# Will this change to a Trainium2 kernel pass its check?

The kernel runs 3 model parts in a row (qwen306, citri, f5) on the 8 cores of one Trainium2 chip. It is written with Tile and Bass and kept as a source tree under src/, which a build step joins into one file. The check builds it, runs it in the instruction-level simulator with the race detector on, and compares the outputs with a reference. The source before the change passes.

## The change

~~~diff
--- a/src/citri/config.py
+++ b/src/citri/config.py
@@ -8,6 +8,6 @@
 POSITIONS = 640
 EPS = 1e-6
 AHEAD = (3, 7)
-WARM = {"halo": 7, "gelu": 8, "pool": (2, 4), "gate": (5, 6)}
+WARM = {"halo": 7, "gelu": 8, "pool": (2, 4), "gate": (0, 6)}
 EDGE = 52
 
--- a/src/citri/plan.py
+++ b/src/citri/plan.py
@@ -24,8 +24,8 @@
     "g16": (20928, [P, 6], BF16),
     "cx0": (51648, [P, 3, 88], BF16),
     "cx1": (52192, [P, 3, 88], BF16),
-    "cy0": (52736, [P, 3, 88], BF16),
-    "cy1": (22880, [P, 3, 88], BF16),
+    "cy0": (53760, [P, 3, 88], BF16),
+    "cy1": (54304, [P, 3, 88], BF16),
     "part": (20992, [P, 6], F32),
     "parts": (21024, [P, 8, 6], F32),
     "pool": (21216, [P, 6], F32),
--- a/src/f5/plan.py
+++ b/src/f5/plan.py
@@ -12,7 +12,7 @@
     "th": (16128, [P, 8], F32),
     "sc16": (16160, [P, 8], BF16),
     "modS": (58944, [P, 6], F32),
-    "mod": (58976, [P, 48], F32),
+    "mod": (16192, [P, 48], F32),
     "mod1": (59168, [P, 16], F32),
     "mb": (59232, [P, 16], F32),
     "bias": (59296, [P, 3], F32),
--- a/src/schedule.py
+++ b/src/schedule.py
@@ -50,23 +50,23 @@
         halo.gather(k, x, 2)
 def citri(k):
     t, f = k.t, k.f
-    with exchange(k, t["parts"][:]) as x:
+    mod = (f["mod"][:].rearrange("p (r f) -> p r f", r=8), f["modS"][:], "R p f -> S p R f")
+    with exchange(k, t["parts"][:], mod[0], sems=2) as x:
         block(k, 0)
         sums(k, x)
+        x.all_gather(mod, sem=1)
     gate(k, 0, "fup3")
-    mod = (f["mod"][:].rearrange("p (r f) -> p r f", r=8), f["modS"][:], "R p f -> S p R f")
     entry = [(f["hA"][:].rearrange("p r k t -> p r (k t)"), f["hS"][:].rearrange("p k t -> p (k t)"), "R p f -> S p R f"), (f["rsA"][:], f["rsS"][:], "R p f -> S p R f")]
     y0 = qwen_output.rows(k, 64, 128)
-    with exchange(k, t["parts"][:], *(out for out, _, _ in (mod, *entry)), *(out[:, 1:] for out, _ in y0), sems=5) as x:
-        x.all_gather(mod, sem=1)
+    with exchange(k, t["parts"][:], *(out for out, _, _ in entry), *(out[:, 1:] for out, _ in y0), sems=4) as x:
         block(k, 1)
         sums(k, x)
-        x.to_zero(y0, sem=4)
+        x.to_zero(y0, sem=3)
         gate(k, 1, None, lambda s: setup.prepare(k, s), lambda s, i, ready: setup.mean(k, s, i, ready))
         f5_attention.centre(k)
-        x.gather_each(entry[0], sem=2)
+        x.gather_each(entry[0], sem=1)
         f5_attention.norm(k)
-        x.gather_each(entry[1], sem=3, wait=True)
+        x.gather_each(entry[1], sem=2, wait=True)
         citri_output.own_rows(k)
 def f5(k):
     f, rows = k.f, (citri_output.rows(k), qwen_output.rows(k, 0, 64))
~~~

## Review

The change moves cy0, cy1 and mod to new SBUF offsets, gathers mod one exchange earlier and alters one WARM tuple. What order of phases does src/schedule.py set, and what lies between the exchanges in the function citri that the change edits?

~~~text
$ cat -n src/schedule.py | sed -n '1,80p'
1	from src.citri import output as citri_output
2	from src.citri import halo
3	from src.citri import plan as cplan
4	from src.citri.gate import gate
5	from src.citri.mix import block, sums
6	from src.common.arena import KEEP
7	from src.common.exchange import exchange
8	from src.common.kit import ACT, DVE, SP
9	from src.f5 import attention as f5_attention
10	from src.f5 import mlp as f5_mlp
11	from src.f5 import output as f5_output
12	from src.f5 import plan as fplan
13	from src.f5 import setup
14	from src.f5.config import PARTS
15	from src.qwen306 import mlp as qmlp
16	from src.qwen306 import output as qwen_output
17	from src.qwen306 import plan as qplan
18	from src.qwen306.attention import Woven
19	from src.qwen306.oproj import own_x
20	from src.qwen306.start import start, vectors
21	def plans(k):
22	    plan = k.arena.plan
23	    k.q = plan(qplan.TABLE, "q") | plan(qplan.IN_RING, "q", 0)
24	    k.t = plan(cplan.TABLE, "c") | plan(cplan.IN_RING, "c", 0)
25	    k.f = plan(fplan.TABLE, "f") | plan(fplan.KEPT, "f", KEEP)
26	    k.stream.plan(qplan.loads(k.ins))
27	    k.stream.plan(cplan.loads(k.ins), cplan.ELSEWHERE)
28	    k.stream.plan(fplan.loads(k.ins))
29	def run(k):
30	    plans(k)
31	    qwen(k)
32	    citri(k)
33	    f5(k)
34	def qwen(k):
35	    q = k.q
36	    start(k)
37	    k.rank(SP, ACT)
38	    own_x(k)
39	    k.stream.fill("up2")
40	    vectors(k)
41	    with exchange(k, q["mixRB"][:], q["mixRA"][:], sems=2) as x:
42	        Woven(k).run("cup00")
43	        for sem, half in enumerate("BA"):
44	            x.all_to_all([tuple(q[f"mix{side}{half}"][:].rearrange("p r h t -> p r (h t)") for side in "RS")], "R p S f -> S p R f", sem=sem)
45	    k.rank(DVE)
46	    qmlp.own_pass(k)
47	    with exchange(k, q["partR0"][:], q["partR1"][:], k.t["eA"][:], sems=3) as x:
48	        qmlp.partner_pass(k, x)
49	        qmlp.finish(k, "fwo0")
50	        halo.gather(k, x, 2)
51	def citri(k):
52	    t, f = k.t, k.f
53	    with exchange(k, t["parts"][:]) as x:
54	        block(k, 0)
55	        sums(k, x)
56	    gate(k, 0, "fup3")
57	    mod = (f["mod"][:].rearrange("p (r f) -> p r f", r=8), f["modS"][:], "R p f -> S p R f")
58	    entry = [(f["hA"][:].rearrange("p r k t -> p r (k t)"), f["hS"][:].rearrange("p k t -> p (k t)"), "R p f -> S p R f"), (f["rsA"][:], f["rsS"][:], "R p f -> S p R f")]
59	    y0 = qwen_output.rows(k, 64, 128)
60	    with exchange(k, t["parts"][:], *(out for out, _, _ in (mod, *entry)), *(out[:, 1:] for out, _ in y0), sems=5) as x:
61	        x.all_gather(mod, sem=1)
62	        block(k, 1)
63	        sums(k, x)
64	        x.to_zero(y0, sem=4)
65	        gate(k, 1, None, lambda s: setup.prepare(k, s), lambda s, i, ready: setup.mean(k, s, i, ready))
66	        f5_attention.centre(k)
67	        x.gather_each(entry[0], sem=2)
68	        f5_attention.norm(k)
69	        x.gather_each(entry[1], sem=3, wait=True)
70	        citri_output.own_rows(k)
71	def f5(k):
72	    f, rows = k.f, (citri_output.rows(k), qwen_output.rows(k, 0, 64))
73	    with exchange(k, f["mA"][:], *(out[:, 1:] for move in rows for out, _ in move), sems=4) as x:
74	        x.to_zero(*rows, sem=1, after=3)
75	        f5_attention.qkv(k)
76	        qwen_output.store(k, "B")
77	        citri_output.store(k)
78	        f5_attention.attention(k)
79	        x.all_to_all([(f["mA"][:], f["mS"][:])], "R p S t -> S p R t")
80	    parts = [(f[f"y2all{i}"][:], f[f"y2all{i}"][:, 0]) for i in range(PARTS)]
~~~

By the diff of the schedule, mod is now gathered after sums of block 0, with semaphore 1 of the earlier exchange. How does src/common/exchange.py send, count semaphores, and wait?

~~~text
$ cat -n src/common/exchange.py | sed -n '1,57p'
1	from contextlib import contextmanager
2	from concourse import mybir
3	from concourse.replica_groups import CoreAddress, get_dma_mask_from_physical, logical_to_physical_core_id
4	ALL = [list(range(8))]
5	@contextmanager
6	def exchange(k, *outs, stream=None, sems=1):
7	    with k.tc.collective(replica_groups=ALL, shared_outs=list(outs), sems=sems, stream=stream, alternate_barrier_sems=True) as cc:
8	        yield Group(k, cc)
9	class Group:
10	    def __init__(self, k, cc):
11	        self.k, self.cc = k, cc
12	    def all_to_all(self, pairs, pattern, sem=0):
13	        inc = sum(self.cc.remote_dma_broadcast_einops(out, src, remote_sem=self.cc.sems[sem], rearrange=pattern) for out, src in pairs)
14	        self.cc.wait_inc(self.cc.sems[sem], inc, acquire=[out for out, _ in pairs])
15	    def all_gather(self, *moves, sem=0):
16	        inc = sum(self.cc.remote_dma_broadcast_einops(out, src, remote_sem=self.cc.sems[sem], repeat=pattern) for out, src, pattern in moves)
17	        self.cc.wait_inc(self.cc.sems[sem], inc, acquire=[out for out, _, _ in moves])
18	    def gather_each(self, *moves, sem=0, wait=False):
19	        for got, (out, src, pattern) in zip(self.cc.sems[sem:], moves):
20	            inc = self.cc.remote_dma_broadcast_einops(out, src, remote_sem=got, repeat=pattern)
21	            self.cc.wait_inc(got, inc, acquire=[out], block_collective=wait and out is moves[-1][0])
22	    def arms(self):
23	        for arm in self.k.tc.SwitchCoreId([mybir.EngineType.Pool]):
24	            rank, me = arm.logical % 8, arm.pa.phys
25	            def route(to, frm=me, arm=arm, rank=rank):
26	                phys = logical_to_physical_core_id(arm.logical - rank + to, arm.node_id_4)
27	                at = CoreAddress.from_physical(phys)
28	                return dict(pid=at.pnc, routing_id=at.rid, dma_engine_mask=get_dma_mask_from_physical(frm, phys))
29	            yield arm, rank, route
30	    def to_partner(self, *moves):
31	        for _, rank, route in self.arms():
32	            way = route(rank ^ 1)
33	            for sem, (out, src) in zip(self.cc.sems, moves):
34	                self.cc.remote_dma(out, src, remote_sem=sem, **way)
35	            got = way["dma_engine_mask"].bit_count()
36	        for sem, (out, _) in zip(self.cc.sems, moves):
37	            self.cc.wait_inc(sem, got, acquire=[out])
38	    def enter_zero(self, *outs):
39	        for _, rank, _ in self.arms():
40	            if not rank:
41	                self.cc.wait_entry_barrier(synchronizes=list(outs))
42	    def to_zero(self, *moves, sem=0, after=None, entered=False):
43	        for arm, rank, route in self.arms():
44	            if not rank and not entered:
45	                self.cc.wait_entry_barrier(synchronizes=[out[:, 1:] for move in moves for out, _ in move])
46	            for got, move in zip(self.cc.sems[sem:], moves):
47	                if rank:
48	                    way = route(0)
49	                    sent = {} if after is None else dict(local_sem=self.cc.sems[after])
50	                    for out, src in move:
51	                        self.cc.remote_dma(out[:, rank], src, remote_sem=got, **way, **sent)
52	                    if sent:
53	                        self.cc.wait_inc(sent["local_sem"], len(move) * way["dma_engine_mask"].bit_count(), acquire_for_writing=[src for _, src in move], block_collective=True)
54	                else:
55	                    peers = [logical_to_physical_core_id(arm.logical + r, arm.node_id_4) for r in range(1, 8)]
56	                    inc = sum(route(0, frm=p)["dma_engine_mask"].bit_count() for p in peers)
57	                    self.cc.wait_inc(got, inc * len(move), acquire=[out[:, 1:] for out, _ in move])
~~~

Which offsets and sizes does src/f5/plan.py give to mod, modS and the tiles around offset 16192?

~~~text
$ cat -n src/f5/plan.py | sed -n '1,62p'
1	from src.common.arena import BF16, F32, P
2	from src.f5.config import PARTS, WIDE
3	KEPT = {
4	    "turn": (5504, [P, P], BF16),
5	    "cosT": (6144, [P, 512], BF16),
6	    "sinT": (7168, [P, 512], BF16),
7	}
8	TABLE = {
9	    "cnat": (74240, [P, 2, 4, 32], BF16),
10	    "c32": (66048, [32, 2, 512], BF16),
11	    "spread": (68096, [32, P], BF16),
12	    "th": (16128, [P, 8], F32),
13	    "sc16": (16160, [P, 8], BF16),
14	    "modS": (58944, [P, 6], F32),
15	    "mod": (58976, [P, 48], F32),
16	    "mod1": (59168, [P, 16], F32),
17	    "mb": (59232, [P, 16], F32),
18	    "bias": (59296, [P, 3], F32),
19	    "rs": (59328, [P, 1], F32),
20	    "sh16": (59360, [P, 8], BF16),
21	    "wt": (59392, [P, 384], F32),
22	    "xb": (0, [P, 8, 64], F32),
23	    "cen": (2048, [P, 8, 64], F32),
24	    "nrm": (4096, [P, 8, 64], F32),
25	    "sq": (6144, [P, 8, 64], BF16),
26	    "hS": (7168, [P, 6, 64], BF16),
27	    "rsS": (7936, [P, 64], F32),
28	    "rsA": (2048, [P, 8, 64], F32),
29	    "hA": (22880, [P, 8, 6, 64], BF16),
30	    "qn": (36864, [P, 3, 512], F32),
31	    "qb": (16384, [P, 3, 512], BF16),
32	    "t1": (59392, [P, 2, 512], BF16),
33	    "t2": (61440, [P, 2, 512], BF16),
34	    "qkT": (63488, [P, 2, 512], BF16),
35	    "V": (65536, [P, 4, 2, 66], BF16),
36	    "dg": (70912, [P, 64], F32),
37	    "row": (20480, [P, 2, 128], BF16),
38	    "mix": (20992, [P, 2, 128], BF16),
39	    "peak": (21504, [P, 8], BF16),
40	    "rinv": (21536, [P, 8], F32),
41	    "probT": (24576, [P, 2, 1024], BF16),
42	    "mS": (28800, [P, 8, 64], BF16),
43	    "mA": (29824, [P, 8, 64], BF16),
44	    "x2": (30848, [P, 8, 64], F32),
45	    "h2": (61440, [P, 8, 66], BF16),
46	    "bup": (60928, [P, 16], F32),
47	    "hid": (67840, [P, 16, 64], BF16),
48	    "y2T": (69888, [P, 8, 64], BF16),
49	    "x16": (71168, [P, 8, 64], BF16),
50	    **{f"y2all{i}": (36864 + 4096 * i, [64, 8, WIDE], BF16) for i in range(PARTS)},
51	}
52	def loads(ins):
53	    def cut(k, a=0, b=None):
54	        return lambda t: t[:].rearrange("p (k n) -> p k n", k=k)[:, :, a:b]
55	    def rows(w):
56	        return w.rearrange("(k p) n -> p k n", p=P)
57	    out = [(f"fmod{j}", 3072, [(cut(4), rows(ins["f5_w_mod"][512 * j : 512 * (j + 1), :]))]) for j in range(2)]
58	    out.append(("fqkv", 3072, [(cut(8, 128 * j, 128 * (j + 1)), rows(ins[f"f5_w_{n}"])) for j, n in enumerate("qkv")]))
59	    out += [(f"fwo{j}", 4096, [(cut(4), rows(ins["f5_w_o"][512 * j : 512 * (j + 1), :]))]) for j in range(2)]
60	    out += [(f"fup{j}", 4096, [(cut(8), rows(ins["f5_w_up"][:, 512 * j : 512 * (j + 1)]))]) for j in range(4)]
61	    out += [(f"fdown{j}", 4096, [(cut(4), rows(ins["f5_w_down"][512 * j : 512 * (j + 1), :]))]) for j in range(4)]
62	    return out
~~~

Which offsets and sizes does src/citri/plan.py give to cy0, cy1, cx0, cx1 and to whatever lies at 16192, 52736, 53760 and 54304?

~~~text
$ cat -n src/citri/plan.py | sed -n '1,57p'
1	from src.citri.config import EDGE
2	from src.common.arena import BF16, F32, P, WORK
3	TABLE = {
4	    "dg0": (53760, [P, 30, 128], BF16),
5	    "dg1": (61440, [P, 30, 128], BF16),
6	    "xc0": (4096, [P, 6, 96], BF16),
7	    **{f"y16{g}": (5248 + 576 * g, [P, 3, 96], BF16) for g in range(2)},
8	    "eS": (6400, [P, 2, EDGE], BF16),
9	    "eA": (49152, [P, 12, 2, EDGE], BF16),
10	    "pre0": (8576, [P, 4, 92], F32),
11	    "cen": (10784, [P, 6, 92], F32),
12	    "sq": (35328, [P, 6, 128], BF16),
13	    "pre1": (14112, [P, 4, 92], F32),
14	    "bias": (15616, [P, 12], F32),
15	    "mean": (15680, [P, 92], F32),
16	    "rstd": (10048, [P, 92], F32),
17	    "h": (70080, [P, 6, 94], BF16),
18	    "hid": (71264, [P, 12, 94], BF16),
19	    "yb": (16384, [P, 6, 92], F32),
20	    "x1": (18592, [P, 6, 92], F32),
21	    "lsb": (16064, [P, 2, 6], F32),
22	    "sums": (20800, [P, 12, 2], F32),
23	    "g1": (20896, [P, 6], F32),
24	    "g16": (20928, [P, 6], BF16),
25	    "cx0": (51648, [P, 3, 88], BF16),
26	    "cx1": (52192, [P, 3, 88], BF16),
27	    "cy0": (52736, [P, 3, 88], BF16),
28	    "cy1": (22880, [P, 3, 88], BF16),
29	    "part": (20992, [P, 6], F32),
30	    "parts": (21024, [P, 8, 6], F32),
31	    "pool": (21216, [P, 6], F32),
32	    "pool16": (21248, [P, 6], BF16),
33	    "z16": (21280, [P, 1], BF16),
34	    "gate": (21312, [P, 6], F32),
35	    "lsh": (21344, [P, 2, 6], F32),
36	    "rs": (21408, [P, 1], F32),
37	    "diag": (21440, [P, 92], F32),
38	    "y1T": (21824, [P, 6, 88], BF16),
39	}
40	IN_RING = {"y1all": (33024, [P, 8, 768], BF16)}
41	ELSEWHERE = {"cup12": WORK + 36864, "cdown10": WORK + 43008}
42	def loads(ins):
43	    def cut(k):
44	        return lambda t: t[:, 0:3072].rearrange("p (k n) -> p k n", k=k)
45	    def rows(w):
46	        return w.rearrange("(k p) n -> p k n", p=P)
47	    out = []
48	    for b in (0, 1):
49	        for j in range(3):
50	            out.append((f"cup{b}{j}", 3072, [(cut(6), rows(ins[f"citri_w_up{b}"][:, 512 * j : 512 * (j + 1)]))]))
51	        for j in range(3):
52	            out.append((f"cdown{b}{j}", 3072, [(cut(4), rows(ins[f"citri_w_down{b}"][512 * j : 512 * (j + 1), :]))]))
53	        out.append((f"cse{b}", 1344, [
54	            (lambda t: t[:, 0:576].rearrange("p (k n) -> p k n", k=6), rows(ins[f"citri_w_sq{b}"])),
55	            (lambda t: t[0:96, 576:1344], ins[f"citri_w_ex{b}"][:, :]),
56	        ]))
57	    return out
~~~

The exchange file showed that all_gather sends and at once registers a wait on the given semaphore with acquire on the target. The plan files put dg0 at 53760 (30*128*2 = 7680 bytes, to 61440), which covers new cy0, new cy1 and modS. When does src/citri/mix.py write and read dg0?

~~~text
$ cat -n src/citri/mix.py | sed -n '1,80p'
1	from concourse import mybir
2	from src.common.mm import blocks, chain, cols
3	from src.common.norm import rstd_diagonal, spread
4	from src.common.order import Section
5	from src.common.warm import warm
6	from src.citri.config import A_AT, AHEAD, B_AT, C, COLS, CT, EPS, HT, TAPS, WARM
7	from src.citri.halo import blank_outside, own_columns
8	from src.f5 import setup as f5
9	ALU, ACT, AX = mybir.AluOpType, mybir.ActivationFunctionType, mybir.AxisListType
10	BACK = 1024.0 / C
11	def diagonals(k, s, b, part):
12	    for i in range(10 * part, 10 * part + 10):
13	        m = s.dve(k.nc.vector.tensor_scalar(out=k.t[f"dg{b}"][:, i, :], in0=k.consts.ident[:], scalar1=k.consts.col(f"taps{b}", i), scalar2=None, op0=ALU.mult))
14	    s.ends_at(m, k.t[f"dg{b}"], k.consts.cols[1], k.consts.ident)
15	def sums(k, x):
16	    x.all_gather((k.t["parts"][:], k.t["part"][:], "R p f -> S p R f"))
17	def y_of(k, b, i):
18	    return cols(k.arena.bank(0), i, COLS[b]) if i < 3 else k.arena.bank((1, 5, 4)[i - 3])[:, 0 : COLS[b]]
19	def three(bank, n):
20	    return bank[:, 0 : 3 * n].rearrange("p (k n) -> p k n", k=3)
21	def conv(k, s, b, bank, x, g):
22	    n, dg = COLS[b], k.t[f"dg{b}"]
23	    for i in range(3 * g, 3 * g + 3):
24	        m = chain(s, cols(k.arena.bank(bank), i % 3, n), [(dg[:, j * CT + i, :], x(i)[:, j : j + n]) for j in range(TAPS)])
25	    return s.pe(m)
26	def layer_scale(k, s):
27	    nc, t, c = k.nc, k.t, k.consts
28	    for b in (0, 1):
29	        m = s.dve(nc.vector.tensor_scalar(out=t["lsh"][:, b, :], in0=c.span(f"ls{b}"), scalar1=0.5, scalar2=None, op0=ALU.mult))
30	    s.dve.need(m)
31	    for b in (0, 1):
32	        m = s.dve(nc.vector.tensor_tensor(out=t["lsb"][:, b, :], in0=t["lsh"][:, b, :], in1=c.span(f"b_down{b}"), op=ALU.mult))
33	    s.ends_at(m, t["lsh"], t["lsb"])
34	def last_column(k, s, b):
35	    n = COLS[b]
36	    m = s.dve(k.nc.vector.tensor_copy(k.t["h"][:, :, n : n + 1], k.consts.span(f"b_a{b}").unsqueeze(2)))
37	    s.ends_at(m, k.t["h"])
38	    return m
39	def centred(k, s):
40	    nc, t, c, ar, n = k.nc, k.t, k.consts, k.arena, COLS[0]
41	    xc, tap = t["xc0"], c.where["taps0"][1]
42	    own = own_columns(k, s)
43	    warm(k, s, WARM["halo"], 4)
44	    s.pe.need(own)
45	    wide = lambda i: c.cols16[:, tap + i : tap + i + 1].to_broadcast([128, 128])
46	    m = chain(s, ar.bank(2)[:, 0:n], [(wide(j * CT + i), xc[:, i, j : j + n]) for i in range(CT) for j in range(TAPS)])
47	    s.act.need(s.pe(m))
48	    m = s.act(nc.scalar.activation(t["mean"][:, 0:n], ar.bank(2)[:, 0:n], ACT.Copy, scale=-1.0 / C))
49	    s.dve.need(m)
50	    last_column(k, s, 0)
51	    for g in range(2):
52	        done = conv(k, s, 0, g, lambda i: xc[:, i, :], g)
53	        s.dve.need(done)
54	        cen = s.dve(nc.vector.tensor_tensor(out=t["cen"][:, 3 * g : 3 * g + 3, 0:n], in0=three(ar.bank(g), n), in1=t["mean"][:, 0:n].unsqueeze(1).to_broadcast([128, 3, n]), op=ALU.add))
55	        yield cen
56	    s.ends_at(done, t["dg0"], c.cols16)
57	    s.ends_at(cen, ar.psum[0], t["mean"])
58	def joined(k, s):
59	    nc, t, n = k.nc, k.t, COLS[1]
60	    for g in range(2):
61	        bank = three(k.arena.bank(AHEAD[g]), n)
62	        for i in range(3 * g, 3 * g + 3):
63	            m = s.dve(nc.vector.scalar_tensor_tensor(out=t["cen"][:, i, 0:n], in0=bank[:, i % 3, :], scalar=t["g1"][:, i : i + 1], in1=t[f"cx{g}"][:, i % 3, :], op0=ALU.mult, op1=ALU.add))
64	        cen = t["cen"][:, 3 * g : 3 * g + 3, 0:n]
65	        s.dve.need(m)
66	        m = s.dve(nc.vector.scalar_tensor_tensor(out=cen, in0=k.arena.bank(0)[:, 0:n].unsqueeze(1).to_broadcast([128, 3, n]), scalar=-BACK, in1=cen, op0=ALU.mult, op1=ALU.add))
67	        yield m
68	    s.ends_at(m, t["cx0"], t["cx1"], k.arena.psum[0])
69	def block(k, b):
70	    nc, t, c, ar = k.nc, k.t, k.consts, k.arena
71	    n = COLS[b]
72	    part = lambda name, g: t[name][:, 3 * g : 3 * g + 3, 0:n]
73	    with Section(k, f"citri_mix{b}") as s:
74	        if b == 0:
75	            layer_scale(k, s)
76	            cond = f5.silu_cond(k, s)
77	        sq, h = [], []
78	        gain = c.span(f"g_a{b}").unsqueeze(2)
79	        for g, cen in enumerate(joined(k, s) if b else centred(k, s)):
80	            s.act.need(cen)
~~~

Where does the gate use cy and the two callbacks of block 1?

~~~text
$ cat -n src/citri/gate.py | sed -n '1,80p'
1	from concourse import mybir
2	from src.citri.mix import conv, last_column, three
3	from src.common.mm import chain, cols
4	from src.common.order import Section
5	from src.common.warm import warm
6	from src.citri.config import AHEAD, COLS, CT, POSITIONS, WARM
7	ALU, ACT, AX = mybir.AluOpType, mybir.ActivationFunctionType, mybir.AxisListType
8	class Ahead:
9	    def __init__(self, k, s):
10	        self.k, self.s, self.acc, self.got = k, s, k.arena.bank(0)[:, 0 : COLS[1]], []
11	    def conv(self, g):
12	        k, s = self.k, self.s
13	        done = conv(k, s, 1, AHEAD[g], lambda i: k.t[f"y16{g}"][:, i % 3, :], g)
14	        s.act.need(done)
15	        self.got.append(s.act(k.nc.scalar.copy(k.t[f"cy{g}"][:], three(k.arena.bank(AHEAD[g]), COLS[1]))))
16	        s.ends_at(self.got[g], k.arena.psum[AHEAD[g] // 2])
17	        s.ends_at(done, k.t[f"y16{g}"])
18	        return done
19	    def mean(self):
20	        for name, first in (("cx", True), ("cy", False)):
21	            for i in range(CT):
22	                self.s.pe.need(None if first else self.got[i // 3])
23	                self.k.nc.tensor.matmul(self.acc, self.k.consts.ones[:], self.k.t[f"{name}{i // 3}"][:, i % 3, :], start=first and i == 0, stop=False)
24	    def gated(self, ready):
25	        s, t = self.s, self.k.t
26	        s.pe.need(ready)
27	        for i in range(CT):
28	            m = self.k.nc.tensor.matmul(self.acc, t["g16"][:, i : i + 1].to_broadcast([128, 128]), t[f"cy{i // 3}"][:, i % 3, :], start=False, stop=i == CT - 1)
29	        s.ends_at(s.pe(m), self.k.arena.psum[0], *(t[x] for x in ("cx0", "cx1", "cy0", "cy1", "g16", "dg1")), self.k.consts.ones)
30	def gate(k, b, fill, during=None, behind=None):
31	    nc, t, c, ar = k.nc, k.t, k.consts, k.arena
32	    n = COLS[b]
33	    with Section(k, f"citri_gate{b}") as s:
34	        if b:
35	            during(s)
36	            x, yb, rest = t["x1"][:, :, 2 : 2 + n], t["yb"][:, :, 0:n], t["cen"][:, :, 0:n]
37	            ready = s.dve(nc.vector.tensor_tensor(out=rest, in0=yb, in1=x, op=ALU.add))
38	        else:
39	            last_column(k, s, 1)
40	            ahead = Ahead(k, s)
41	            s.sp.need(ahead.conv(0))
42	            k.stream.pump(s, fill)
43	        warm(k, s, WARM["pool"][b], 6)
44	        total = m = s.dve(nc.vector.tensor_reduce(out=t["pool"][:], in_=t["parts"][:].rearrange("p r f -> p f r"), axis=AX.X, op=ALU.add))
45	        s.dve.need(m)
46	        m = s.dve(nc.vector.scalar_tensor_tensor(out=t["pool16"][:], in0=t["pool"][:], scalar=1.0 / POSITIONS, in1=c.span(f"b_down{b}"), op0=ALU.mult, op1=ALU.add))
47	        w, _ = k.stream.use(s, f"cse{b}")
48	        s.pe.need(m)
49	        z = ar.bank(4)[0:96, 16:17]
50	        s.dve.need(s.pe(chain(s, z, [(cols(w.t, i, 96), t["pool16"][:, i : i + 1]) for i in range(CT)])))
51	        m = s.dve(nc.vector.tensor_scalar(out=t["z16"][0:96, :], in0=z, scalar1=c.col(f"b_sq{b}")[0:96, :], scalar2=0.0, op0=ALU.add, op1=ALU.max))
52	        if b == 0:
53	            ahead.conv(1)
54	        s.pe.need(m)
55	        gate, at = ar.bank(4)[:, 24:30], c.where[f"b_ex{b}"][1]
56	        nc.tensor.matmul(gate, c.ident[:], c.cols16[:, at : at + CT], start=True, stop=False)
57	        for i in range(CT):
58	            m = nc.tensor.matmul(gate[:, i : i + 1], w.t[0:96, 576 + 128 * i : 704 + 128 * i], t["z16"][0:96, :], start=False, stop=i == CT - 1)
59	        last = s.pe(m)
60	        if b == 0:
61	            ahead.mean()
62	        warm(k, s, WARM["gate"][b], 6)
63	        s.act.need(last)
64	        ex = s.act(nc.scalar.activation(t["gate"][:], gate, ACT.Tanh, scale=0.5))
65	        s.dve.need(ex)
66	        if b:
67	            s.dve.need(ready)
68	            for i in range(CT):
69	                m = s.dve(nc.vector.scalar_tensor_tensor(out=t["y1T"][:, i, :], in0=yb[:, i, :], scalar=t["gate"][:, i : i + 1], in1=rest[:, i, :], op0=ALU.mult, op1=ALU.add))
70	                behind(s, i, m)
71	            s.ends_at(m, t["y1T"], t["x1"], t["yb"], t["cen"])
72	        else:
73	            m = s.dve(nc.vector.tensor_scalar(out=t["g1"][:], in0=t["gate"][:], scalar1=1.0, scalar2=None, op0=ALU.add))
74	            s.ends_at(m, t["g1"])
75	            s.act.need(ex)
76	            ahead.gated(s.act(nc.scalar.activation(t["g16"][:], t["gate"][:], ACT.Copy, scale=2.0**-10)))
77	        k.stream.free(s, f"cse{b}", last)
78	        s.ends_at(ex, ar.psum[2])
79	        s.ends_at(last, c.cols16, c.ident)
80	        s.ends_at(m, *(t[x] for x in ("pool", "pool16", "z16", "gate")), c.cols[1], c.cols[2])
~~~

Where is modS written, and where is mod read?

~~~text
$ cat -n src/f5/setup.py | sed -n '1,80p'
1	from concourse import mybir
2	from src.common.mm import blocks, chain, cols, turn_blocks
3	from src.f5.config import GATE_A, GATE_M, KT, SCALE, SCALE_A, SCALE_M, SHIFT_A
4	ALU, ACT = mybir.AluOpType, mybir.ActivationFunctionType
5	def load(k, s):
6	    for j, n in enumerate(("f5_cos", "f5_sin")):
7	        m = s.dma(k.loads[2], k.f["cnat"][:, j], k.ins[n].rearrange("(i p) f -> p i f", p=128))
8	    s.ends_at(m, k.f["cnat"])
9	def tables(k, s):
10	    nc, f, ar = k.nc, k.f, k.arena
11	    a = s.pool(nc.gpsimd.memset(f["turn"][:], 0.0))
12	    b = s.pool(nc.gpsimd.memset(f["spread"][:], 0.0))
13	    s.pool.need(a, b)
14	    for odd, fill in ((1, 1.0), (0, -1.0)):
15	        half = f["turn"][:].rearrange("p (i e) -> p i e", e=2)[:, :, odd]
16	        turn = s.pool(nc.gpsimd.affine_select(out=half, in_=half, pattern=[[-2, 64]], compare_op=ALU.not_equal, fill=fill, base=odd - 1, channel_multiplier=1))
17	    wide = f["spread"][:].rearrange("p (h i e) -> p h i e", h=2, e=2)
18	    spread = s.pool(nc.gpsimd.affine_select(out=wide, in_=wide, pattern=[[0, 2], [-1, 32], [0, 2]], compare_op=ALU.not_equal, fill=1.0, base=0, channel_multiplier=1))
19	    s.dve.need(s.pe(turn_blocks(s, ar.bank16(7), [f["cnat"][:, j, i, :] for j in range(2) for i in range(4)])))
20	    m = s.dve(nc.vector.tensor_copy(f["c32"][:].rearrange("p j n -> p (j n)"), ar.bank16(7)[0:32, :]))
21	    for j, n in enumerate(("cosT", "sinT")):
22	        yield
23	        s.pe.need(m, spread)
24	        s.dve.need(s.pe(nc.tensor.matmul(ar.bank(7), f["spread"][:], f["c32"][:, j, :], start=True, stop=True)))
25	        m = s.dve(nc.vector.tensor_copy(f[n][:], ar.bank(7)))
26	    s.ends_at(turn, f["turn"])
27	    s.ends_at(m, f["spread"], f["cnat"], f["c32"], f["cosT"], f["sinT"], ar.psum[3])
28	def silu_cond(k, s):
29	    nc, f, cond = k.nc, k.f, k.consts.span("f5_cond")
30	    m = s.act(nc.scalar.activation(f["th"][:], cond, ACT.Tanh, scale=0.5))
31	    s.dve.need(m)
32	    m = s.dve(nc.vector.scalar_tensor_tensor(out=f["th"][:], in0=f["th"][:], scalar=1.0, in1=cond, op0=ALU.add, op1=ALU.mult))
33	    s.dve.need(m)
34	    m = s.dve(nc.vector.tensor_scalar(out=f["sc16"][:], in0=f["th"][:], scalar1=0.5, scalar2=None, op0=ALU.mult))
35	    s.ends_at(m, f["th"], f["sc16"], k.consts.cols[2])
36	    return m
37	def modulate(k, s, acc, ready):
38	    f = k.f
39	    s.pe.need(ready)
40	    w = [k.stream.use(s, f"fmod{j}") for j in range(2)]
41	    s.pe.need(*[loaded for _, loaded in w])
42	    for i in range(6):
43	        m = chain(s, acc[:, i : i + 1], [(cols(blocks(w[kk // 4][0].t, 4)[:, kk % 4, :], i), f["sc16"][:, kk : kk + 1]) for kk in range(KT)])
44	    last = s.pe(m)
45	    for j in range(2):
46	        k.stream.free(s, f"fmod{j}", last)
47	    s.ends_at(last, f["sc16"])
48	    return last
49	def keep(k, s, acc, done):
50	    s.dve.need(done)
51	    m = s.dve(k.nc.vector.tensor_tensor(out=k.f["modS"][:], in0=acc, in1=k.consts.span("f5_b_mod"), op=ALU.add))
52	    s.ends_at(m, k.f["modS"], k.consts.cols[2])
53	    return m
54	def derived(k, s):
55	    nc, f, c = k.nc, k.f, k.consts
56	    for j, (scale, gate, bias) in enumerate(((SCALE_A, GATE_A, "f5_b_o"), (SCALE_M, GATE_M, "f5_b_down"))):
57	        nc.vector.tensor_scalar(out=f["mod1"][:, 8 * j : 8 * j + 8], in0=f["mod"][:, 8 * scale : 8 * scale + 8], scalar1=1.0, scalar2=None, op0=ALU.add)
58	        m = s.dve(nc.vector.tensor_tensor(out=f["mb"][:, 8 * j : 8 * j + 8], in0=f["mod"][:, 8 * gate : 8 * gate + 8], in1=c.span(bias), op=ALU.mult))
59	    s.ends_at(m, f["mod"], f["mod1"], f["mb"], c.cols[2])
60	    return m
61	def prepare(k, s):
62	    nc, f, c = k.nc, k.f, k.consts
63	    item, loaded = k.stream.use(s, "fqkv")
64	    w, acc = blocks(item.t, KT), k.arena.bank(3)
65	    sh = s.dve(nc.vector.tensor_copy(f["sh16"][:], f["mod"][:, 8 * SHIFT_A : 8 * SHIFT_A + 8]))
66	    s.pe.need(loaded, sh)
67	    for j in range(3):
68	        m = chain(s, acc[:, j : j + 1], [(cols(w[:, kk, :], j), f["sh16"][:, kk : kk + 1]) for kk in range(KT)])
69	    shifted = s.pe(m)
70	    s.dve.need(derived(k, s), shifted)
71	    for j, (n, scale) in enumerate((("q", 1.0), ("k", SCALE), ("v", 1.0))):
72	        m = s.dve(nc.vector.tensor_scalar(out=f["bias"][:, j : j + 1], in0=acc[:, j : j + 1], scalar1=c.col(f"f5_b_{n}"), scalar2=scale, op0=ALU.add, op1=ALU.mult))
73	    s.ends_at(m, f["bias"], k.arena.psum[1], c.cols[2])
74	    s.ends_at(shifted, f["sh16"], item.t)
75	def scale_weights(k, s):
76	    nc, f, m = k.nc, k.f, None
77	    item = k.stream.use(s, "fqkv")[0]
78	    w, gain = blocks(item.t, KT), lambda i: f["mod1"][:, i : i + 1]
79	    for i in range(6):
80	        if i < 2:
~~~

Those lines answered most of it: dg0 is read by conv of block 0 and ends at line 56, cy is written at gate.py line 15 and ends at line 29, keep writes modS at line 51 of setup.py, prepare and derived read mod. Hazards named: (a) cy over dg0, (b) mod at 16192 over tiles of other tables, (c) semaphores of the exchange, (d) wait order in the queues. How does src/common/order.py derive order between overlapping tiles?

~~~text
$ cat -n src/common/order.py | sed -n '1,45p'
1	from typing import NamedTuple
2	class Mark(NamedTuple):
3	    lane: object
4	    n: int
5	class Lane:
6	    def __init__(self, engine, sem):
7	        self.engine, self.sem, self.n, self.seen = engine, sem, 0, {}
8	    def __call__(self, inst):
9	        inst.then_inc(self.sem, 1)
10	        self.n += 1
11	        return Mark(self, self.n)
12	    def need(self, *marks):
13	        for m in marks:
14	            if m is not None and self.seen.get(m.lane, 0) < m.n:
15	                self.engine.wait_ge(m.lane.sem, m.n)
16	                self.seen[m.lane] = m.n
17	class Section:
18	    def __init__(self, kit, name):
19	        self.kit, self.name, nc = kit, name, kit.nc
20	        self.pe = Lane(nc.tensor, kit.sems["pe"])
21	        self.act = Lane(nc.scalar, kit.sems["act"])
22	        self.dve = Lane(nc.vector, kit.sems["dve"])
23	        self.pool = Lane(nc.gpsimd, kit.sems["pool"])
24	        self.sp = Lane(nc.sync, kit.sems["sp"])
25	        self.dmas, self.ends, self.done = {}, {}, {}
26	    def __enter__(self):
27	        self.guard = self.kit.tc.tile_critical(name=self.name, done=self.done)
28	        self.guard.__enter__()
29	        return self
30	    def dma(self, sem, out, in_, engine=None):
31	        lane = self.dmas.setdefault(id(sem), Lane(None, sem))
32	        (engine or self.kit.nc.sync).dma_start(out=out, in_=in_).then_inc(sem, 16)
33	        lane.n += 16
34	        return Mark(lane, lane.n)
35	    def ends_at(self, mark, *tensors):
36	        for t in tensors:
37	            self.ends[id(t)] = (t, mark)
38	    def __exit__(self, *exc):
39	        if exc[0] is None:
40	            for t, mark in self.ends.values():
41	                self.done.setdefault((mark.lane.sem, mark.n), []).append(t[:])
42	            for lane in (self.pe, self.act, self.dve, self.pool, self.sp, *self.dmas.values()):
43	                if lane.n:
44	                    self.done.setdefault((lane.sem, lane.n), [])
45	        return self.guard.__exit__(*exc)
~~~

Which qwen306 tiles in src/qwen306/plan.py lie over offset 16192 to 16384 or over 53760 to 54832?

~~~text
$ cat -n src/qwen306/plan.py | sed -n '1,63p'
1	from src.common.arena import BF16, F32, P
2	from src.qwen306.config import GROUPS, PIECES
3	QKV = (("q", 0, 256), ("k", 256, 128), ("v", 384, 128))
4	TABLE = {
5	    **{f"xin{i}": (2048 * i, [P, 1024], BF16) for i in range(8)},
6	    "xT": (66048, [P, 4, 8, 128], BF16),
7	    "ropeA": (20480, [P, 8, 2, 128], BF16),
8	    "ropeB": (24576, [P, 8, 2, 128], BF16),
9	    "cos": (32768, [P, 8, 64], BF16),
10	    "sin": (33792, [P, 8, 64], BF16),
11	    "gain": (35840, [P, 256], BF16),
12	    "ga16": (36352, [P, 8], BF16),
13	    "ga": (36384, [P, 8], F32),
14	    "qk": (36864, [P, 2, 384], BF16),
15	    "t1": (38400, [P, 2, 384], BF16),
16	    "t2": (39936, [P, 2, 384], BF16),
17	    "rop": (41472, [P, 2, 384], BF16),
18	    "junkx0": (43008, [P, 1024], BF16),
19	    "junkx1": (16384, [P, 1024], BF16),
20	    "junk": (28672, [P, 2, 384], BF16),
21	    "stat": (45056, [P, 128], F32),
22	    "qkT": (45568, [P, 3, 1024], BF16),
23	    "V": (30208, [P, 8, 130], BF16),
24	    "mix": (34816, [P, 2, 256], BF16),
25	    "peak": (36416, [P, 16], F32),
26	    "rinv": (36480, [P, 16], F32),
27	    **{f"prob{i}": (4096 * i, [P, 2, 1024], BF16) for i in range(2)},
28	    "probT": (8192, [P, 2, 2048], BF16),
29	    "wsq": (53760, [P, 2048], BF16),
30	    "wsk": (64000, [P, 1024], BF16),
31	    "wsv": (18432, [P, 1024], BF16),
32	    **{f"mix{side}{half}": (at, [P, 8, 2, 64], BF16)
33	       for side, half, at in (("S", "A", 53760), ("S", "B", 55808), ("R", "A", 57856), ("R", "B", 59904))},
34	    "xo": (61952, [P, 1024], BF16),
35	    "xoT": (64000, [P, 8, 128], BF16),
36	    "x2T": (0, [P, 8, 128], F32),
37	    "sqT": (16384, [P, 8, 128], BF16),
38	    "h2T": (18432, [P, 8, 128], BF16),
39	    "hidO": (20480, [P, 12, 128], BF16),
40	    "hidP": (23552, [P, 12, 128], BF16),
41	    "h2P": (8576, [P, 8, 128], BF16),
42	    "h2S": (14720, [P, 8, 128], BF16),
43	    **{f"part{side}{i}": (at + 3072 * i, [P, (6, 2)[i], 128], F32) for side, at in (("S", 10624), ("R", 70144)) for i in range(2)},
44	    "sil": (26624, [P, 2, 512], F32),
45	    "rb": (30720, [P, 128], F32),
46	    "y0T": (31232, [P, 8, 128], BF16),
47	    "y0n": (33280, [P, 1024], BF16),
48	}
49	IN_RING = {f"y0all{i}": (at, [P, 8, c1 - c0], BF16) for i, (at, (c0, c1)) in enumerate(zip((54528, 60672, 122112), PIECES))}
50	def loads(ins):
51	    def cut(k):
52	        return lambda t: t[:].rearrange("p (k n) -> p k n", k=k)
53	    def rows(w):
54	        return w.rearrange("(k p) n -> p k n", p=P)
55	    out = [(f"w{w}", 8 * n, [(cut(8), ins[f"qwen306_w_{w}"].rearrange("(p k) n -> p k n", k=8))]) for w, _, n in QKV]
56	    for j in range(4):
57	        out.append((f"wo{j}", 4096, [(cut(4), rows(ins["qwen306_w_o"][512 * j : 512 * (j + 1), :]))]))
58	    for j in range(GROUPS):
59	        for w in ("gate", "up"):
60	            out.append((f"{w}{j}", 4096, [(cut(8), rows(ins[f"qwen306_w_{w}"][:, 512 * j : 512 * (j + 1)]))]))
61	    for j in range(GROUPS):
62	        out.append((f"down{j}", 4096, [(cut(4), rows(ins["qwen306_w_down"][512 * j : 512 * (j + 1), :]))]))
63	    return out
~~~

Answers: order.py gives Tile the marks of ends_at per section and the last count of each lane used. In qwen306/plan.py, h2S at 14720 (8*128*2 = 2048, to 16768) covers mod at 16192, as do probT and xin7, which both end at 16384; h2S and hA's freed overlap with old cy1 weigh most. Where does the library define collective, its barriers and wait_inc?

~~~text
$ grep -rnE 'alternate_barrier_sems|def collective|def wait_entry_barrier|block_collective|def wait_inc|shared_outs|acquire_for_writing' lib/concourse
(library or docs, not printed)
~~~

The grep pointed to lib/concourse/tile.py line 607 on for the collective's rules. What do the lines of tile.py say on sources and on the entry barrier?

~~~text
$ cat -n lib/concourse/tile.py | sed -n '592,671p'
(library or docs, not printed)
~~~

tile.py said that a send without local_sem gets a completion that Tile tracks, and that a ready signal waits, among other things, until arrivals already declared have come in, both for its own slots and for the slots of the collective before it under the same token, leaving out what that collective settled. This look follows hazard (b) at h2S (14720 to 16768, over mod at 16192). Where does own_pass send h2S?

~~~text
$ cat -n src/qwen306/mlp.py | sed -n '60,132p'
60	            tile(bank, c0, c0, 0, early)
61	    for g, (bank, c0, c1) in enumerate(groups):
62	        for m8 in range(c0, c1):
63	            m = tile(bank, m8, c0, early if m8 == c0 else 0)
64	        last = s.pe(m)
65	        each(g, last)
66	    return last
67	def own_pass(k):
68	    nc, q, ar = k.nc, k.q, k.arena
69	    with exchange(k, q["h2P"][:]) as x:
70	        with Section(k, "qwen_own") as s:
71	            h, rest = oproj(k, s)
72	            k.stream.pump(s, "cdown10")
73	            def late():
74	                r = rest()
75	                s.dve.need(r, h[1])
76	                for b in (0, 4):
77	                    m = s.dve(nc.vector.tensor_tensor(out=q["h2S"][:, b : b + 4, :], in0=q["h2T"][:, b : b + 4, :], in1=q["rb"][:].unsqueeze(1).to_broadcast([128, 4, 128]), op=ALU.mult))
78	                s.ends_at(m, q["h2S"], ar.psum[2])
79	                return r
80	            last, prod = gate_up(k, s, q["h2T"], q["hidO"], [h[kk // 4] for kk in range(KT)], False, f5_tables(k, s), late)
81	            s.ends_at(last, q["h2T"])
82	            s.ends_at(prod[-1], q["hidO"])
83	            blank_edges(k, s)
84	        x.to_partner((q["h2P"][:], q["h2S"][:]))
85	def partner_pass(k, x):
86	    nc, q, ar = k.nc, k.q, k.arena
87	    with Section(k, "qwen_partner") as s:
88	        last, prod = gate_up(k, s, q["h2P"], q["hidP"], [None] * KT, True)
89	        k.stream.pump(s, "cse1")
90	        s.ends_at(last, q["h2P"])
91	        groups = (4, 0, 4), (5, 4, 6), (1, 6, 8)
92	        def keep(g, mark):
93	            bank, c0, c1 = groups[g]
94	            s.act.need(mark)
95	            part, at = (q["partS0"], c0) if g < 2 else (q["partS1"], 0)
96	            m = s.act(nc.scalar.copy(flat(part[:, at : at + c1 - c0, :]), ar.bank(bank)[:, 0 : 128 * (c1 - c0)]))
97	            s.ends_at(m, part, ar.psum[bank // 2])
98	        last = down(k, s, q["hidP"], prod, groups, keep)
99	        s.ends_at(last, q["hidP"], *(k.stream.items[f"down{j}"].t for j in range(GROUPS)))
100	    x.to_partner(*((q[f"partR{i}"][:], q[f"partS{i}"][:]) for i in range(2)))
101	def finish(k, fill):
102	    nc, q, ar = k.nc, k.q, k.arena
103	    groups = (6, 0, 4), (7, 4, 6), (3, 6, 8)
104	    with Section(k, "qwen_down") as s:
105	        y, whole = [], []
106	        for i, (c0, c1) in enumerate(((0, 6), (6, 8))):
107	            whole.append(s.dve(nc.vector.tensor_tensor(out=flat(q["x2T"][:, c0:c1, :]), in0=flat(q["x2T"][:, c0:c1, :]), in1=flat(q[f"partR{i}"][:]), op=ALU.add)))
108	            s.ends_at(whole[i], q[f"partR{i}"])
109	        def output(g, mark):
110	            bank, c0, c1 = groups[g]
111	            acc = ar.bank(bank)[:, 0 : 128 * (c1 - c0)]
112	            s.dve.need(mark, whole[g // 2])
113	            if g < 2:
114	                edges(k, s, acc.rearrange("p (k n) -> p k n", n=128), q["x2T"], c0, c1)
115	            y.append(s.dve(nc.vector.tensor_tensor(out=flat(q["y0T"][:, c0:c1, :]), in0=acc, in1=flat(q["x2T"][:, c0:c1, :]), op=ALU.add)))
116	            s.ends_at(y[-1], ar.psum[bank // 2])
117	        last = down(k, s, q["hidO"], [None] * GROUPS, groups, output)
118	        s.sp.need(y[-1])
119	        k.stream.pump(s, fill)
120	        for j in range(GROUPS):
121	            k.stream.free(s, f"down{j}", last)
122	        for kk in range(KT):
123	            s.pe.need(y[(kk > 3) + (kk > 5)])
124	            m = turn_blocks(s, cols(ar.bank16(0), kk), [q["y0T"][:, kk, :]])
125	        turned = s.pe(m)
126	        s.act.need(turned)
127	        out = s.act(nc.scalar.copy(q["y0n"][:], ar.bank16(0)))
128	        nc.scalar.preload_act_table(ACT.Gelu_apprx_tanh)
129	        s.ends_at(last, q["hidO"])
130	        s.ends_at(y[-1], q["x2T"])
131	        s.ends_at(turned, q["y0T"], k.consts.ident)
132	        s.ends_at(out, q["y0n"], ar.psum[0])
~~~

mlp.py lines 69 to 84 send h2S through to_partner without a local_sem. The lines by which the ready signal waits for a target's earlier local users were not reached, so that point stays open, though existing targets such as parts depend on it too. Of the hazards named, the slot indices closed on lines that were read. Does the changed kernel pass the check?

## Verdict

1. The change gathers mod in the exchange of block 0, moves mod to 16192 (192 bytes, to 16384), moves cy0 and cy1 to 53760 and 54304, and sets the first gate warm to 0.
2. cy: dg0 covers both new places. mix.py line 56 ends dg0 in the block 0 section; gate.py line 15 writes cy in the next section, line 29 ends it. cy1 ends at 54832, below modS at 58944.
3. mod: in the citri and f5 tables sc16 ends at 16176, and yb and qb begin at 16384. The qwen tile h2S (14720 to 16768) covers mod, but is sent by mlp.py line 84, without local_sem, two exchanges earlier, so Tile tracks that completion.
4. Slots: parts 0 and mod 1, then parts 0, hA 1, rsA 2 and y0 3 are distinct. By tile.py's text the next ready signal waits, among other things, for arrivals already declared for its own slots and for the slots of the collective before it under the same token, leaving out what that collective settled.
5. Blocking: keep writes modS (setup.py line 51); no cycle was seen for its gather.
6. Open: the lines by which the ready signal waits for h2S's earlier users were not reached. That weighs most; the tracked targets make order likely. Outcome: passes.

Forecast: passes.

## The check

~~~text
tile_stack_qwen306_citri_f5.py: 33 modules, 1999 lines
Relative error of output 0 in the simulator: 3.041e-03
Relative error of output 1 in the simulator: 3.607e-03
Relative error of output 2 in the simulator: 4.467e-03
1 passed
~~~

## What the pass rests on

The run passed, and the place of mod now lets its arrivals fall while block 0 runs; 58976 lies in dg0, which block 0 reads. How does the simulator's race detector treat a write that comes from another core?

~~~text
$ grep -rnE 'RaceCondition|class .*Race|potentially conflicting with|remote.*race|race.*remote' lib/concourse
(library or docs, not printed)
~~~

This look, independent of the detector, asks how the ready signal relates to the targets. Which lines of lib/concourse/tile.py name the signal and shared_outs?

~~~text
$ grep -rnE 'ready.signal|shared_outs|releases?=|def remote_sem_ready|collective_ready' lib/concourse/tile.py
(library or docs, not printed)
~~~

The first grep did not show how a remote write is judged. The second pointed to tile.py line 2329 and lines 2414 to 2429, where shared_outs is a parameter and is later joined with shared_ins. What does the ready signal record for them, and what orders later local users of overlapping bytes?

~~~text
$ cat -n lib/concourse/tile.py | sed -n '2405,2484p'
(library or docs, not printed)
~~~

The lines read showed that the ready signal is emitted when the collective opens, ahead of block 0, and that shared_ins and shared_outs are joined in one tuple; how later local users are ordered was not shown. Does putting only mod back into the bytes of dg0, with its gather still in the first exchange, open a race with block 0?

The place at 16192 keeps peers' mod arrivals out of dg0. The ready signal is traced before block 0, and the gather now belongs to that exchange. With mod back at 58976, its 192 bytes lie in dg0 (53760 to 61440), whose taps conv still reads in mix.py line 52 after the signal. Nothing seen makes a fast peer's send wait for a slower core's conv. The detector should likely report the remote write to mod and that matmul read as unordered.

~~~diff
--- a/src/f5/plan.py
+++ b/src/f5/plan.py
@@ -12,7 +12,7 @@
     "th": (16128, [P, 8], F32),
     "sc16": (16160, [P, 8], BF16),
     "modS": (58944, [P, 6], F32),
-    "mod": (16192, [P, 48], F32),
+    "mod": (58976, [P, 48], F32),
     "mod1": (59168, [P, 16], F32),
     "mb": (59232, [P, 16], F32),
     "bias": (59296, [P, 3], F32),
~~~

The build likely succeeds; the run likely ends in a RaceCondition, a data race between a peer's remote write into f_mod and the block 0 conv matmul that reads dg0.

~~~text
tile_stack_qwen306_citri_f5.py: 33 modules, 1999 lines
E   concourse.bass_interp.WorkerRaceCondition: Worker process crashed during simulation: 1 (exit code 1), 2 (exit code 1), 3 (exit code 1), 4 (exit code 1), 5 (exit code 1), 6 (exit code 1), 8 (exit code 1)
E   Worker 1 raised bass_rust.RaceCondition: Multi-core race on timed_kernel/f_mod_213: prior op issued by core 0, current op issued by core 6 (detected on core 0)
E   WRITE(timed_kernel/f_mod_213) without proper synchronization with prior op READ(timed_kernel/c_dg0_170) which is core 0 PE instruction #1416, but this WRITE is only synchronized with core 0 PE instructions through #1357.
E   Prior Instruction I-4297 :  PE Matmult out=[dt.float32@pair0_set+184:[[1024, 128], [1, 92]]] in=[dt.bfloat16@timed_kernel/c_xc0_172_set+195:[[576, 128], [1, 92]], dt.bfloat16@timed_kernel/c_dg0_170_set+2560:[[3840, 128], [1, 128]]] start_tensor_calc=False stop_tensor_calc=False tile_size=(128, 128) tile_position=(0, 0)  layer=timed_kernel
E   Current Instruction I-4741 :  PL RemoteDMABroadcastHostgenTriggerAnt wait:S[lane_pe]>=107 out=[dt.float32@timed_kernel/f_mod_213_set:[[48, 128], [1, 48]]] in=[dt.float32@timed_kernel/f_modS_212_set:[[6, 128], [1, 6]]] contiguous_bytes=24 remote_sem=137 remote_sem_name=collective_7_88 local_sem_update=SyncUpdate(sync_type='semaphore', id=146, ant_name='DMAHOSTGEN3_88', update_mode='sem-add-imm', update_value=16, update_reg=None) src_stride_d=0 src_stride_i=262144 src_stride_j=0 dst_stride_s=24 dst_stride_i=262144 dst_stride_j=0 dim_i=128 dim_j=1 dst_shared=False cce=0 cce_dtype=0 replica_group_size=8 port_peer_only=False  layer=timed_kernel
E   Prior READ AP: PhysicalAccessPattern(ap=[[3840, 128], [1, 128]], offset=2560, dtype=dt.bfloat16, dynamic_ap_info=None, memref='timed_kernel/c_dg0_170', memsetref='timed_kernel/c_dg0_170_set', shape_register=None, bass_ap=None)
E   Current WRITE AP: PhysicalAccessPattern(ap=[[48, 128], [1, 6]], offset=36, dtype=dt.float32, dynamic_ap_info=None, memref='timed_kernel/f_mod_213', memsetref='timed_kernel/f_mod_213_set', shape_register=None, bass_ap=None)
E   Shadow view of prior READ:710
E   Shadow view of current WRITE:1841
E   Prior Instruction Traceback:
E     File "test_sim_stack_qwen306_citri_f5.py", line 1161, in test_tile_stack_qwen306_citri_f5
E       _rtest()
E     File "test_sim_stack_qwen306_citri_f5.py", line 867, in test_tile_stack_qwen306_citri_f5
E       _ret = tile_stack_qwen306_citri_f5_kernel(tc, ins, outs)
E     File "src/main.py:12, in tile_stack_qwen306_citri_f5_kernel
E       schedule__run(common_kit__Kit(tc, ins, outs, stack))
E     File "src/schedule.py:32, in schedule__run
E       schedule__citri(k)
E     File "src/schedule.py:55, in schedule__citri
E       citri_mix__block(k, 0)
E     File "src/citri/mix.py:79, in citri_mix__block
E       for g, cen in enumerate(citri_mix__joined(k, s) if b else citri_mix__centred(k, s)):
E     File "src/citri/mix.py:52, in citri_mix__centred
E       done = citri_mix__conv(k, s, 0, g, lambda i: xc[:, i, :], g)
E     File "src/citri/mix.py:24, in citri_mix__conv
E       m = common_mm__chain(s, common_mm__cols(k.arena.bank(bank), i % 3, n), [(dg[:, j * citri_config__CT + i, :], x(i)[:, j : j + n]) for j in range(citri_config__TAPS)])
E     File "src/common/mm.py:5, in common_mm__chain
E       m = s.kit.nc.tensor.matmul(acc, lhs, rhs, start=first and i == 0, stop=not more and i == len(pairs) - 1)
E   Current Instruction Traceback:
E     File "test_sim_stack_qwen306_citri_f5.py", line 1161, in test_tile_stack_qwen306_citri_f5
E       _rtest()
E     File "test_sim_stack_qwen306_citri_f5.py", line 867, in test_tile_stack_qwen306_citri_f5
E       _ret = tile_stack_qwen306_citri_f5_kernel(tc, ins, outs)
E     File "src/main.py:12, in tile_stack_qwen306_citri_f5_kernel
E       schedule__run(common_kit__Kit(tc, ins, outs, stack))
E     File "src/schedule.py:32, in schedule__run
E       schedule__citri(k)
E     File "src/schedule.py:57, in schedule__citri
E       x.all_gather(mod, sem=1)
E     File "src/common/exchange.py:16, in all_gather
...
E       trigger = self.tc.nc.gpsimd.remote_dma_broadcast_einops(
E     File "concourse/bass.py", line 830, in remote_dma_broadcast_einops
E   (The other workers' errors are in this exception's `raised`, and on stderr.)
1 failed
~~~

## Why

In src/schedule.py the gather of mod now belongs to the exchange opened before block 0, whose conv (called at src/citri/mix.py line 52) reads dg0. In src/f5/plan.py mod moved from 58976, inside dg0 (53760 to 61440), to 16192, so peers' writes of mod no longer land in those bytes. The changed kernel passed. With only mod put back at 58976, the run ended in a RaceCondition: core 6's write to f_mod was unordered with core 0's matmul read of c_dg0. The runs do not isolate the moves of cy0 and cy1, the warm count of 0, the new semaphore indices, or what orders mod after h2S.

Here mod inside dg0 held when its exchange opened after block 0 and raced when it opened before, while mod outside dg0 held with the earlier exchange.

Read before the verdict: src/schedule.py:1-80, src/common/exchange.py:1-57, src/f5/plan.py:1-62, src/citri/plan.py:1-57, src/citri/mix.py:1-80, src/citri/gate.py:1-80, src/f5/setup.py:1-80, src/common/order.py:1-45, src/qwen306/plan.py:1-63, lib/concourse/tile.py:592-671, src/qwen306/mlp.py:60-132.
